# Will this change to a Trainium2 kernel pass its check?

The kernel runs 3 model parts in a row (pythia, gemma, granited) on the 8 cores of one Trainium2 chip. It is written with Tile and Bass and kept as a source tree under src/, which a build step joins into one file. The check builds it, runs it in the instruction-level simulator with the race detector on, and compares the outputs with a reference. The source before the change passes.

## The change

~~~diff
--- a/src/common/exchange.py
+++ b/src/common/exchange.py
@@ -1,6 +1,4 @@
-from concourse import mybir
-from concourse.replica_groups import get_dma_mask_from_physical, logical_to_physical_core_id
-from src.common.env import CORES, GROUPS
+from src.common.env import GROUPS
 class Round:
     def __init__(self, env, stream, outs, count):
         self.turn, self.sent = 0, {}
@@ -24,20 +22,6 @@
     def arrive(self, turn, block=False):
         sem, inc, out = self.sent.pop(turn)
         self.cc.wait_inc(sem, inc, acquire=[out], block_collective=block)
-def arms(env):
-    for arm in env.tc.SwitchCoreId([mybir.EngineType.Pool], n=128):
-        rank = arm.logical % CORES
-        first = logical_to_physical_core_id(arm.logical - rank, arm.pa.node_id)
-        mask = get_dma_mask_from_physical(arm.pa.phys, first)
-        yield rank, dict(pid=first % CORES, routing_id=arm.pa.rid, dma_engine_mask=mask)
-def to_first(env, ex, every, src):
-    sem, engines = ex.take(), {}
-    for rank, target in arms(env):
-        ex.cc.remote_dma(every[rank, :, :], src, remote_sem=sem, **target)
-        engines[rank] = bin(target["dma_engine_mask"]).count("1")
-    for rank, _ in arms(env):
-        if rank == 0:
-            ex.cc.wait_inc(sem, sum(engines.values()), acquire=[every[:, :, :]])
 def to_owners(ex, recv, part):
     ex.arrive(ex.scatter(recv[:], part[:], "R (S p) a c -> S (R p) a c"))
 
--- a/src/common/owner.py
+++ b/src/common/owner.py
@@ -1,5 +1,5 @@
-from src.common import arena, exchange, norm
-from src.common.env import ACT, ALU, BF16, CORES, F32, P
+from src.common import arena, norm
+from src.common.env import ACT, BF16, F32, P
 TOKENS = 32
 BF_AT = [arena.X, arena.X + 1280]
 KEEP_AT = [arena.X + 2560, arena.X + 5120]
@@ -34,26 +34,4 @@
     return r.unsqueeze(1).to_broadcast([P, n, TOKENS])
 def over_tokens(cols, n):
     return cols.unsqueeze(2).to_broadcast([P, n, TOKENS])
-def rows(env, y, at):
-    tiles = y.shape[1]
-    out = env.arena.sb("own_rows", [TOKENS, tiles, P], BF16, at)
-    for lo in range(0, tiles, 8):
-        n = min(8, tiles - lo)
-        ps = env.state["tp"].next("own_rows_t", [TOKENS, n, P], BF16)
-        for j in range(n):
-            env.nc.tensor.transpose(ps[:, j, :], y[:, lo + j, :], env.consts.ident[:])
-        env.nc.vector.tensor_copy(out=out[:, lo : lo + n, :], in_=ps[:])
-        yield
-    return out[:].rearrange("t k p -> t (k p)")
-class Publish:
-    def __init__(self, env, half, tiles, dest):
-        self.env, self.half, self.dest = env, half, dest
-        self.every = env.nc.dram_tensor(f"all_{dest.name}{half}", [CORES, TOKENS, tiles * P], BF16)
-    def send(self, ex, mine):
-        exchange.to_first(self.env, ex, self.every, mine)
-    def store(self):
-        out = self.dest.rearrange("(i a r p) c -> i a r p c", i=2, a=2, r=CORES)
-        for rank, _ in exchange.arms(self.env):
-            for a in range(2) if rank == 0 else ():
-                self.env.nc.gpsimd.dma_start(out=out[self.half, a], in_=self.every[:, 16 * a : 16 * a + 16, :])
 
--- /dev/null
+++ b/src/common/rank0.py
@@ -0,0 +1,41 @@
+from concourse import mybir
+from concourse.replica_groups import get_dma_mask_from_physical, logical_to_physical_core_id
+from src.common.env import BF16, CORES, P
+from src.common.owner import TOKENS
+BANK_TILES = 8
+def arms(env):
+    for arm in env.tc.SwitchCoreId([mybir.EngineType.Pool], n=128):
+        rank = arm.logical % CORES
+        first = logical_to_physical_core_id(arm.logical - rank, arm.pa.node_id)
+        mask = get_dma_mask_from_physical(arm.pa.phys, first)
+        yield rank, dict(pid=first % CORES, routing_id=arm.pa.rid, dma_engine_mask=mask)
+class Publish:
+    def __init__(self, env, half, tiles, dest):
+        self.env, self.half, self.dest = env, half, dest
+        self.every = env.nc.dram_tensor(f"all_{dest.name}{half}", [CORES, TOKENS, tiles * P], BF16)
+    def send(self, ex, y, at):
+        env, tiles = self.env, y.shape[1]
+        rows = env.arena.sb("own_rows", [TOKENS, tiles * P], BF16, at)
+        sem, total = None, 0
+        for lo in range(0, tiles, BANK_TILES):
+            n = min(BANK_TILES, tiles - lo)
+            cols = slice(P * lo, P * (lo + n))
+            ps = env.state["tp"].next("own_rows_t", [TOKENS, n, P], BF16)
+            for j in range(n):
+                env.nc.tensor.transpose(ps[:, j, :], y[:, lo + j, :], env.consts.ident[:])
+            env.nc.vector.tensor_copy(out=rows[:, cols], in_=ps[:].rearrange("t k p -> t (k p)"))
+            sem, engines = sem or ex().take(), {}
+            for rank, target in arms(env):
+                ex().cc.remote_dma(self.every[rank, :, cols], rows[:, cols], remote_sem=sem, **target)
+                engines[rank] = bin(target["dma_engine_mask"]).count("1")
+            total += sum(engines.values())
+            yield
+        for rank, _ in arms(env):
+            if rank == 0:
+                ex().cc.wait_inc(sem, total, acquire=[self.every[:, :, :]])
+    def store(self):
+        out = self.dest.rearrange("(i a r p) c -> i a r p c", i=2, a=2, r=CORES)
+        for rank, _ in arms(self.env):
+            for a in range(2) if rank == 0 else ():
+                self.env.nc.gpsimd.dma_start(out=out[self.half, a], in_=self.every[:, 16 * a : 16 * a + 16, :])
+
--- a/src/granited/layers.py
+++ b/src/granited/layers.py
@@ -1,7 +1,7 @@
 from src.common import order
 from src.granited import attention, mlp, residual
 from src.granited import config as c
-def run(env, fill, calm, buffers):
+def run(env, fill, calm, buffers, closing):
     feats = env.state["gr"]["entry"]
     last = c.LAYERS - 1
     for layer in range(last + 1):
@@ -25,5 +25,6 @@
             order.finish(keys)
         else:
             residual.store(env, ex)
+        closing(layer)
         ex.close()
 
--- a/src/schedule.py
+++ b/src/schedule.py
@@ -1,6 +1,6 @@
 from contextlib import ExitStack
 from itertools import chain
-from src.common import arena, owner
+from src.common import arena, owner, rank0
 from src.common.arena import Arena, Banks
 from src.common.consts import Consts, fetch_rows, rows_to_columns, split
 from src.common.env import Env
@@ -117,7 +117,7 @@
     step(attention[0])
     gm_owner.arrive(env)
     st["ex"].close()
-    publish = [owner.Publish(env, half, c.KT, env.outs[0]) for half in range(2)]
+    publish = [rank0.Publish(env, half, c.KT, env.outs[0]) for half in range(2)]
     gm_owner.open_round(env, "h2", gm_config.D, arena.G2, "b", [p.every for p in publish])
     gm_qkv.turn_values(env, 0)
     finish(attention[0], gm_mlp.attention_out(env, 0))
@@ -137,11 +137,7 @@
     step(middle[1])
     stream.give(arena.NT, gr_config.ENTRY_AT)
     gr_tables.fetch(env)
-    def send():
-        for half in range(2):
-            mine = yield from owner.rows(env, st[f"y0{half}"], owner.ROWS_AT)
-            publish[half].send(st["ex"], mine)
-    send = send()
+    send = chain(*(publish[half].send(lambda: st["ex"], st[f"y0{half}"], owner.ROWS_AT) for half in range(2)))
     weave(gm_mlp.gate_up(env, 0, 0), (middle[1], 3, 1), after=tick(3, 5))
     weave(gm_mlp.gate_up(env, 0, 1), (middle[1], 0, 1), (send, 0, 1))
     finish(middle[1], send)
@@ -179,20 +175,19 @@
         for base, end in ((owner.KEEP_AT[0], gr_config.SMALL_AT), (gr_config.ENTRY_AT, arena.HA), (arena.RECV, arena.RING), arena.CONSTS["gemma"]):
             env.stream.give(base, end)
         env.stream.pump()
-    def rows(half):
-        st["rows", half] = yield from owner.rows(env, st[f"y1{half}"], owner.LAST_ROWS_AT)
+    def send(half):
+        yield from publish[half].send(lambda: st["ex"], st[f"y1{half}"], owner.LAST_ROWS_AT)
     def buffers(layer):
-        if layer == 0:
+        if layer == 2:
             return []
-        publish[layer] = owner.Publish(env, layer - 1, gm_config.KT, env.outs[1])
+        publish[layer] = rank0.Publish(env, layer, gm_config.KT, env.outs[1])
         return [publish[layer].every]
-    others = [chain(rest(), rows(0)), rows(1), iter(())]
+    others = [chain(rest(), send(0)), send(1), iter(())]
     def calm(layer):
-        if layer:
-            finish(others[layer - 1])
-            publish[layer].send(st["ex"], st["rows", layer - 1])
         if layer == 2:
-            publish[1].store()
-    gr_layers.run(env, lambda layer: step(others[layer]), calm, buffers)
-    publish[2].store()
+            publish[0].store()
+    def closing(layer):
+        finish(others[layer])
+    gr_layers.run(env, lambda layer: step(others[layer]), calm, buffers, closing)
+    publish[1].store()
 
~~~

## Review

The change moves the row publishing of the owners into pieces sent while other work runs, with one semaphore per half. What do lines 1 to 60 of src/common/exchange.py show about how a round takes, counts and releases its semaphores?

~~~text
$ cat -n src/common/exchange.py | sed -n '1,60p'
1	from concourse import mybir
2	from concourse.replica_groups import get_dma_mask_from_physical, logical_to_physical_core_id
3	from src.common.env import CORES, GROUPS
4	class Round:
5	    def __init__(self, env, stream, outs, count):
6	        self.turn, self.sent = 0, {}
7	        outs = [o[tuple(slice(None) for _ in o.shape)] for o in outs]
8	        self.opened = env.tc.collective(replica_groups=GROUPS, shared_outs=outs, sems=count, stream=stream)
9	        self.cc = self.opened.__enter__()
10	    def close(self):
11	        self.opened.__exit__(None, None, None)
12	    def take(self):
13	        self.turn += 1
14	        return self.cc.sems[self.turn - 1]
15	    def _send(self, out, src, **how):
16	        sem = self.take()
17	        inc = self.cc.remote_dma_broadcast_einops(out, src, remote_sem=sem, **how)
18	        self.sent[self.turn] = (sem, inc, out)
19	        return self.turn
20	    def gather(self, out, src, pattern):
21	        return self._send(out, src, repeat=pattern)
22	    def scatter(self, out, src, pattern):
23	        return self._send(out, src, rearrange=pattern)
24	    def arrive(self, turn, block=False):
25	        sem, inc, out = self.sent.pop(turn)
26	        self.cc.wait_inc(sem, inc, acquire=[out], block_collective=block)
27	def arms(env):
28	    for arm in env.tc.SwitchCoreId([mybir.EngineType.Pool], n=128):
29	        rank = arm.logical % CORES
30	        first = logical_to_physical_core_id(arm.logical - rank, arm.pa.node_id)
31	        mask = get_dma_mask_from_physical(arm.pa.phys, first)
32	        yield rank, dict(pid=first % CORES, routing_id=arm.pa.rid, dma_engine_mask=mask)
33	def to_first(env, ex, every, src):
34	    sem, engines = ex.take(), {}
35	    for rank, target in arms(env):
36	        ex.cc.remote_dma(every[rank, :, :], src, remote_sem=sem, **target)
37	        engines[rank] = bin(target["dma_engine_mask"]).count("1")
38	    for rank, _ in arms(env):
39	        if rank == 0:
40	            ex.cc.wait_inc(sem, sum(engines.values()), acquire=[every[:, :, :]])
41	def to_owners(ex, recv, part):
42	    ex.arrive(ex.scatter(recv[:], part[:], "R (S p) a c -> S (R p) a c"))
~~~

Round.take at lines 12 to 14 indexes a fixed list of semaphores by a turn counter, and to_first waits on rank 0 for the summed engine count. In what order does src/schedule.py, from line 81 on, drive the send generator, the rounds and the other weaves?

~~~text
$ cat -n src/schedule.py | sed -n '81,160p'
81	        yield from attention
82	        py_mlp.gelu(env)
83	    weave(py_mlp.up(env), (fills := fill(), 0, 1))
84	    finish(fills)
85	    st["acc"] = acc
86	    for half in range(2):
87	        py_owner.fetch_x(env, half)
88	    def prepare():
89	        py_owner.bias(env, split(rows_to_columns(env, "common", "biases", biases), names, c.KT))
90	        yield
91	        yield from gm_tables.build(env, split(rows_to_columns(env, "gemma", "gains", gains), gm_tables.GAINS, gm_config.KT))
92	        for half in range(2):
93	            yield
94	            py_owner.residual(env, half)
95	    gm_owner.open_round(env, "h", c.D, arena.G, "a")
96	    weave(py_mlp.out(env, 0), (prepare(), 1, 1))
97	    own = st["own_chain"] = [chain(py_owner.run(env, half), gm_owner.enter(env, half)) for half in range(2)]
98	    step(own[0])
99	    def late(n):
100	        stream.paced = n >= 7
101	    weave(py_mlp.out(env, 1), (own[0], 2, 1), after=late)
102	def gemma(env):
103	    st, stream = env.state, env.stream
104	    own = st["own_chain"]
105	    finish(own[0])
106	    gm_owner.arrive(env, block=True)
107	    step(own[1])
108	    tick = lambda at, pages: lambda n: stream.tick(pages, st["mark"]) if n == at else None
109	    gm_qkv.start(env)
110	    weave(gm_qkv.run(env, 0), (own[1], 3, 1), after=tick(3, 3))
111	    attention = [gm_attention.run(env, half) for half in range(2)]
112	    values = gm_qkv.values(env, 0)
113	    step(values)
114	    step(own[1])
115	    step(attention[0])
116	    finish(values, own[1])
117	    step(attention[0])
118	    gm_owner.arrive(env)
119	    st["ex"].close()
120	    publish = [owner.Publish(env, half, c.KT, env.outs[0]) for half in range(2)]
121	    gm_owner.open_round(env, "h2", gm_config.D, arena.G2, "b", [p.every for p in publish])
122	    gm_qkv.turn_values(env, 0)
123	    finish(attention[0], gm_mlp.attention_out(env, 0))
124	    middle = [gm_owner.middle(env, half) for half in range(2)]
125	    step(middle[0])
126	    weave(gm_qkv.run(env, 1), (middle[0], 2, 1), after=tick(2, 3))
127	    values = gm_qkv.values(env, 1)
128	    step(values)
129	    step(attention[1])
130	    finish(values, middle[0])
131	    step(attention[1])
132	    stream.give(arena.G, arena.RECV)
133	    stream.tick(3, st["mark"])
134	    gm_qkv.turn_values(env, 1)
135	    finish(attention[1], gm_mlp.attention_out(env, 1))
136	    gm_owner.arrive(env, block=True)
137	    step(middle[1])
138	    stream.give(arena.NT, gr_config.ENTRY_AT)
139	    gr_tables.fetch(env)
140	    def send():
141	        for half in range(2):
142	            mine = yield from owner.rows(env, st[f"y0{half}"], owner.ROWS_AT)
143	            publish[half].send(st["ex"], mine)
144	    send = send()
145	    weave(gm_mlp.gate_up(env, 0, 0), (middle[1], 3, 1), after=tick(3, 5))
146	    weave(gm_mlp.gate_up(env, 0, 1), (middle[1], 0, 1), (send, 0, 1))
147	    finish(middle[1], send)
148	    gm_owner.arrive(env)
149	    main = gm_mlp.gate_up(env, 1, 0)
150	    step(main)
151	    stream.paced = False
152	    stream.pump(after=st["mark"])
153	    for p in publish:
154	        p.store()
155	    finish(main, gm_mlp.gate_up(env, 1, 1))
156	    st["ex"].close()
157	    gr_residual.open_entry(env)
158	    gr_tables.build(env)
159	    finish(gm_mlp.gate_up(env, 0, 2), gm_mlp.gate_up(env, 1, 2))
160	    stream.give(gm_config.GELU_AT[0], arena.G)
~~~

Lines 140 to 154 show send woven beside gate_up, and both stores issued before the round closes. What do lines 161 to 200 of src/schedule.py show about the last sends, rounds and stores?

~~~text
$ cat -n src/schedule.py | sed -n '161,200p'
161	    finish(gm_mlp.down(env, 0))
162	    st["leave"] = [gm_owner.leave(env, half) for half in range(2)]
163	    first = chain(st["leave"][0], gr_residual.enter(env))
164	    step(first)
165	    keys = gr_attention.turn_keys(env, 0)
166	    weave(gm_mlp.down(env, 1), (first, 2, 1), (keys, 0, 1))
167	    finish(keys)
168	    step(st["leave"][1])
169	    stream.give(owner.LAST_ROWS_AT + 4608, arena.END)
170	    stream.give(arena.HA, gr_config.KT_AT)
171	    stream.pump()
172	    finish(first)
173	    st["ex"].close()
174	def granited(env):
175	    st = env.state
176	    publish = {}
177	    def rest():
178	        yield from st["leave"][1]
179	        for base, end in ((owner.KEEP_AT[0], gr_config.SMALL_AT), (gr_config.ENTRY_AT, arena.HA), (arena.RECV, arena.RING), arena.CONSTS["gemma"]):
180	            env.stream.give(base, end)
181	        env.stream.pump()
182	    def rows(half):
183	        st["rows", half] = yield from owner.rows(env, st[f"y1{half}"], owner.LAST_ROWS_AT)
184	    def buffers(layer):
185	        if layer == 0:
186	            return []
187	        publish[layer] = owner.Publish(env, layer - 1, gm_config.KT, env.outs[1])
188	        return [publish[layer].every]
189	    others = [chain(rest(), rows(0)), rows(1), iter(())]
190	    def calm(layer):
191	        if layer:
192	            finish(others[layer - 1])
193	            publish[layer].send(st["ex"], st["rows", layer - 1])
194	        if layer == 2:
195	            publish[1].store()
196	    gr_layers.run(env, lambda layer: step(others[layer]), calm, buffers)
197	    publish[2].store()
~~~

The closing hook is to be called in src/granited/layers.py before ex.close. What order of fill, calm, store and close does that file have now?

~~~text
$ cat -n src/granited/layers.py | sed -n '1,40p'
1	from src.common import order
2	from src.granited import attention, mlp, residual
3	from src.granited import config as c
4	def run(env, fill, calm, buffers):
5	    feats = env.state["gr"]["entry"]
6	    last = c.LAYERS - 1
7	    for layer in range(last + 1):
8	        keys = attention.turn_keys(env, layer + 1) if layer < last else iter(())
9	        def wait(turns=0):
10	            order.step(keys, turns)
11	            fill(layer)
12	        ex = residual.open_round(env, layer, buffers(layer))
13	        key, value = attention.queries(env, layer, feats)
14	        if layer == 0:
15	            residual.own_entry(env)
16	        calm(layer)
17	        mix = attention.run(env, layer, key, value)
18	        residual.add(env, mlp.attention_out(env, layer, ex, mix, wait), c.RESIDUAL)
19	        feats = residual.share(env, ex, (layer, "g_m"))
20	        wait()
21	        residual.add(env, mlp.run(env, layer, ex, feats, wait), c.RESIDUAL / 2)
22	        if layer < last:
23	            feats = residual.share(env, ex, (layer + 1, "g_a"))
24	            wait(4)
25	            order.finish(keys)
26	        else:
27	            residual.store(env, ex)
28	        ex.close()
~~~

The rows tile is placed at owner.ROWS_AT or owner.LAST_ROWS_AT. Which offsets and neighbours does src/common/owner.py give for these two constants?

~~~text
$ cat -n src/common/owner.py | sed -n '1,60p'
1	from src.common import arena, exchange, norm
2	from src.common.env import ACT, ALU, BF16, CORES, F32, P
3	TOKENS = 32
4	BF_AT = [arena.X, arena.X + 1280]
5	KEEP_AT = [arena.X + 2560, arena.X + 5120]
6	SQ_AT, T_AT, H_AT, R_AT = (arena.X + 7680 + n for n in (0, 1280, 3840, 5120))
7	ROWS_AT = arena.X + 13312
8	X_ROWS_AT = [arena.X + 13312, arena.X + 18432]
9	LAST_ROWS_AT = arena.G2 + 7168
10	def sum_tokens(env, recv):
11	    tiles = recv.shape[2] // P
12	    pieces = []
13	    for lo, n in ((0, (tiles + 1) // 2), ((tiles + 1) // 2, tiles // 2)):
14	        ps = env.state["att"].next("own_sum", [P, n, TOKENS])
15	        for j in range(n):
16	            for a in range(2):
17	                env.state["mark"] = env.nc.tensor.matmul(ps[:, j, 16 * a : 16 * a + 16], lhsT=recv[:, a, P * (lo + j) : P * (lo + j + 1)], rhs=env.consts.token[:], start=True, stop=True)
18	        pieces.append((ps, lo, n))
19	    return pieces
20	def squares(env, pieces, tiles):
21	    sq = env.arena.sb("own_sq", [P, tiles, TOKENS], BF16, SQ_AT)
22	    for src, lo, n in pieces:
23	        env.nc.scalar.activation(out=sq[:, lo : lo + n, :], in_=src[:, 0:n], func=ACT.Square)
24	    return sq
25	def token_rstd(env, sq, eps):
26	    nc, tiles = env.nc, sq.shape[1]
27	    ps = env.state["tp"].next("own_ms", [P, TOKENS])
28	    for k in range(tiles):
29	        nc.tensor.matmul(ps[:], lhsT=env.consts.ones[:], rhs=sq[:, k, :], start=k == 0, stop=k == tiles - 1)
30	    r = env.arena.sb("own_r", [P, 3, TOKENS], F32, R_AT)
31	    norm.rstd(env, r[:, 0], ps[:], tiles * P, eps, r[:, 1:3])
32	    return r[:, 0]
33	def over_tiles(r, n):
34	    return r.unsqueeze(1).to_broadcast([P, n, TOKENS])
35	def over_tokens(cols, n):
36	    return cols.unsqueeze(2).to_broadcast([P, n, TOKENS])
37	def rows(env, y, at):
38	    tiles = y.shape[1]
39	    out = env.arena.sb("own_rows", [TOKENS, tiles, P], BF16, at)
40	    for lo in range(0, tiles, 8):
41	        n = min(8, tiles - lo)
42	        ps = env.state["tp"].next("own_rows_t", [TOKENS, n, P], BF16)
43	        for j in range(n):
44	            env.nc.tensor.transpose(ps[:, j, :], y[:, lo + j, :], env.consts.ident[:])
45	        env.nc.vector.tensor_copy(out=out[:, lo : lo + n, :], in_=ps[:])
46	        yield
47	    return out[:].rearrange("t k p -> t (k p)")
48	class Publish:
49	    def __init__(self, env, half, tiles, dest):
50	        self.env, self.half, self.dest = env, half, dest
51	        self.every = env.nc.dram_tensor(f"all_{dest.name}{half}", [CORES, TOKENS, tiles * P], BF16)
52	    def send(self, ex, mine):
53	        exchange.to_first(self.env, ex, self.every, mine)
54	    def store(self):
55	        out = self.dest.rearrange("(i a r p) c -> i a r p c", i=2, a=2, r=CORES)
56	        for rank, _ in exchange.arms(self.env):
57	            for a in range(2) if rank == 0 else ():
58	                self.env.nc.gpsimd.dma_start(out=out[self.half, a], in_=self.every[:, 16 * a : 16 * a + 16, :])
~~~

The round receives a fixed number of semaphores named count. Where in src are rounds opened, and where are their counts and the publish buffers given?

~~~text
$ grep -rnE 'Round\(|open_round|\.every|ROWS_AT|own_rows|Publish|SMALL_AT|ENTRY_AT' src
src/pythia/owner.py:9:    xo = env.state[f"py_xo{half}"] = env.arena.sb(f"xo{half}", [owner.TOKENS, c.D], BF16, owner.X_ROWS_AT[half])
src/schedule.py:95:    gm_owner.open_round(env, "h", c.D, arena.G, "a")
src/schedule.py:120:    publish = [owner.Publish(env, half, c.KT, env.outs[0]) for half in range(2)]
src/schedule.py:121:    gm_owner.open_round(env, "h2", gm_config.D, arena.G2, "b", [p.every for p in publish])
src/schedule.py:138:    stream.give(arena.NT, gr_config.ENTRY_AT)
src/schedule.py:142:            mine = yield from owner.rows(env, st[f"y0{half}"], owner.ROWS_AT)
src/schedule.py:169:    stream.give(owner.LAST_ROWS_AT + 4608, arena.END)
src/schedule.py:179:        for base, end in ((owner.KEEP_AT[0], gr_config.SMALL_AT), (gr_config.ENTRY_AT, arena.HA), (arena.RECV, arena.RING), arena.CONSTS["gemma"]):
src/schedule.py:183:        st["rows", half] = yield from owner.rows(env, st[f"y1{half}"], owner.LAST_ROWS_AT)
src/schedule.py:187:        publish[layer] = owner.Publish(env, layer - 1, gm_config.KT, env.outs[1])
src/schedule.py:188:        return [publish[layer].every]
src/gemma/owner.py:4:def open_round(env, name, width, at, stream, others=()):
src/gemma/owner.py:8:    env.state["ex"] = exchange.Round(env, stream, [recv, *gm[name], *others], 4 + len(others))
src/common/owner.py:7:ROWS_AT = arena.X + 13312
src/common/owner.py:8:X_ROWS_AT = [arena.X + 13312, arena.X + 18432]
src/common/owner.py:9:LAST_ROWS_AT = arena.G2 + 7168
src/common/owner.py:39:    out = env.arena.sb("own_rows", [TOKENS, tiles, P], BF16, at)
src/common/owner.py:42:        ps = env.state["tp"].next("own_rows_t", [TOKENS, n, P], BF16)
src/common/owner.py:48:class Publish:
src/common/owner.py:51:        self.every = env.nc.dram_tensor(f"all_{dest.name}{half}", [CORES, TOKENS, tiles * P], BF16)
src/common/owner.py:53:        exchange.to_first(self.env, ex, self.every, mine)
src/common/owner.py:58:                self.env.nc.gpsimd.dma_start(out=out[self.half, a], in_=self.every[:, 16 * a : 16 * a + 16, :])
src/granited/layers.py:12:        ex = residual.open_round(env, layer, buffers(layer))
src/granited/config.py:9:ENTRY_AT = NT + 16384
src/granited/config.py:13:SMALL_AT, SMALL_END = X + 13312, X + 23552
src/granited/tables.py:7:        self.env, self.places, self.at = env, {}, c.SMALL_AT
src/granited/residual.py:26:class LayerRound(exchange.Round):
src/granited/residual.py:36:    every = env.state["entry"] = env.arena.sb("gr_entry", [P, CORES, c.KT, 16], BF16, c.ENTRY_AT)
src/granited/residual.py:37:    env.state["ex"] = exchange.Round(env, "c", [recv, every], 3)
src/granited/residual.py:38:def open_round(env, layer, others=()):
src/granited/residual.py:45:    env.state["ex"] = LayerRound(env, f"g{layer % 2}", [*outs, *others], 4 + len(others))
src/granited/residual.py:91:    rows = a.sb("gr_rows", [c.B, c.KT, P], BF16, c.ENTRY_AT)
~~~

The constants place rows at arena.X + 13312 and arena.G2 + 7168, and gr SMALL_AT is X + 13312 too. What does src/granited/residual.py show in LayerRound and share?

~~~text
$ cat -n src/granited/residual.py | sed -n '1,80p'
1	from concourse import bass
2	from src.common import arena, exchange, norm
3	from src.common.env import ACT, ALU, BF16, CORES, F32, P
4	from src.granited import config as c
5	class Feats:
6	    def __init__(self, gained, raw):
7	        self.gained, self.raw = gained, raw
8	def enter(env):
9	    nc, a, st = env.nc, env.arena, env.state["gr"]
10	    own = st["small"].tile("entry", [P, c.KT, 16], BF16)
11	    nc.vector.tensor_copy(out=own[:], in_=env.state["y10"][:, 0 : c.KT, 0:16])
12	    every, ex = env.state["entry"], env.state["ex"]
13	    sent = ex.gather(every[:], own[:], "R f k t -> S f R k t")
14	    yield
15	    ex.arrive(sent, block=True)
16	    raw = every[:, 0:2].rearrange("f r k p -> f k r p")
17	    gained = a.sb("gr_x0g", [P, c.KT, 2, 16], BF16, c.X0_AT)
18	    gain = st["cols"][:, 0 : c.KT].unsqueeze(2).unsqueeze(3).to_broadcast([P, c.KT, 2, 16])
19	    nc.vector.tensor_tensor(out=gained[:], in0=raw, in1=gain, op=ALU.mult)
20	    st["entry"] = Feats(lambda k: gained[:, k].rearrange("f r p -> f (r p)"), raw)
21	def own_entry(env):
22	    st = env.state["gr"]
23	    st["x"] = st["small"].tile("x", [P, c.OWN, c.B], F32)
24	    mine = env.state["entry"][:, 0:2, bass.ds(env.nc.vector.partition_id() * c.OWN, c.OWN), :]
25	    env.nc.vector.tensor_copy(out=st["x"][:].rearrange("f k (r p) -> f r k p", r=2), in_=mine)
26	class LayerRound(exchange.Round):
27	    def __init__(self, env, stream, outs, count):
28	        super().__init__(env, stream, outs, count)
29	        self.outs = iter(outs)
30	    def share(self, src, pattern):
31	        out = next(self.outs)
32	        self.arrive(self.gather(out[:], src[:], pattern))
33	        return out
34	def open_entry(env):
35	    recv = env.state["recv"] = env.arena.sb("recv", [P, 2, 2304], BF16, arena.RECV)
36	    every = env.state["entry"] = env.arena.sb("gr_entry", [P, CORES, c.KT, 16], BF16, c.ENTRY_AT)
37	    env.state["ex"] = exchange.Round(env, "c", [recv, every], 3)
38	def open_round(env, layer, others=()):
39	    last = layer == c.LAYERS - 1
40	    shapes = [(2,), (2, c.OWN), (c.FF // P,), (c.OWN,) if last else (2, c.OWN)]
41	    at, outs = c.ROUND_AT, []
42	    for n, shape in enumerate(shapes):
43	        outs.append(env.arena.sb(f"gr_all{n}", [P, CORES, *shape, c.B], BF16, at))
44	        at += 2048 if n else 1024
45	    env.state["ex"] = LayerRound(env, f"g{layer % 2}", [*outs, *others], 4 + len(others))
46	    return env.state["ex"]
47	def add(env, acc, scale):
48	    st = env.state["gr"]
49	    env.nc.vector.scalar_tensor_tensor(out=st["x"][:], in0=acc[:], scalar=scale, in1=st["x"][:], op0=ALU.mult, op1=ALU.add)
50	def share(env, ex, gain):
51	    nc, st = env.nc, env.state["gr"]
52	    pay = st["small"].tile("pay", [P, 2, c.OWN, c.B], BF16)
53	    at = st["gains"][gain]
54	    for j in range(c.OWN):
55	        nc.vector.tensor_scalar_mul(out=pay[:, 0, j, :], in0=st["x"][:, j, :], scalar1=st["cols"][:, at + j : at + j + 1])
56	    nc.scalar.copy(out=pay[:, 1], in_=st["x"][:])
57	    every = ex.share(pay, "R f g k t -> S f R g k t")
58	    return Feats(lambda k: every[:, k // c.OWN, 0, k % c.OWN, :], every[:, :, 1])
59	def squares(env, feats):
60	    sq = env.state["gr"]["small"].tile("sq", [P, c.KT, c.B], BF16)
61	    raw = feats.raw
62	    out = sq[:].rearrange("f k (r p) -> f k r p", r=2) if raw.shape[1] == c.KT else sq[:].rearrange("f (r k) t -> f r k t", k=c.OWN)
63	    env.nc.vector.tensor_tensor(out=out, in0=raw, in1=raw, op=ALU.mult)
64	    env.state["gr"]["sq"] = sq
65	def token_rstd(env):
66	    nc, st = env.nc, env.state["gr"]
67	    ps = env.state["tp"].next("gr_ms", [P, c.B])
68	    for k in range(c.KT):
69	        nc.tensor.matmul(ps[:], lhsT=env.consts.ones[:], rhs=st["sq"][:, k, :], start=k == 0, stop=k == c.KT - 1)
70	    r = st["small"].tile("rstd", [P, c.B], F32)
71	    norm.rstd(env, r[:], ps[:], c.D, c.EPS, st["small"].tile("rstd_tmp", [P, 2, c.B], F32))
72	    return r
73	def row_totals(env):
74	    st = env.state["gr"]
75	    st["totals"] = env.state["tp"].next("gr_totals", [c.B, 1])
76	    for k in range(c.KT):
77	        env.nc.tensor.matmul(st["totals"][:], lhsT=st["sq"][:, k, :], rhs=env.consts.ones[:, 0:1], start=k == 0, stop=k == c.KT - 1)
78	def row_rstd(env):
79	    nc, st = env.nc, env.state["gr"]
80	    r = st["small"].tile("row_rstd", [P, 4], F32)
~~~

The changed sends issue several remote_dma on one semaphore and one wait for the sum. Where in lib/concourse are remote_dma, wait_inc, collective and sems defined?

~~~text
$ grep -rnE 'def (remote_dma|wait_inc|collective|sems|remote_dma_broadcast|SwitchCoreId)|class .*Collective' lib/concourse
(library or docs, not printed)
~~~

LayerRound takes four share semaphores plus one per publish buffer, and the grep pointed to lib/concourse/tile.py, lines 603, 727 and 1108. What does the context do from line 603 on, on entry, sems and waits?

~~~text
$ cat -n lib/concourse/tile.py | sed -n '603,682p'
(library or docs, not printed)
~~~

The same grep gave wait_inc at line 727 of lib/concourse/tile.py. How does it record the acquired tensors and the expected count, and may it be issued once after many sends?

~~~text
$ cat -n lib/concourse/tile.py | sed -n '683,762p'
(library or docs, not printed)
~~~

The same grep gave the ring of semaphore slots at line 2110 of lib/concourse/tile.py. How are slots sized and handed out when rounds change from 4 and 5 semaphores to 5 and 4?

~~~text
$ cat -n lib/concourse/tile.py | sed -n '2100,2160p'
(library or docs, not printed)
~~~

Line 183 of src/schedule.py places rows at LAST_ROWS_AT, G2 plus 7168. Which offsets does src/granited/config.py give for its rounds and tiles there?

~~~text
$ cat -n src/granited/config.py | sed -n '1,40p'
1	from src.common.arena import G2, HA, NT, X
2	LAYERS, B, D, HEADS, HD, PAST, FF = 3, 32, 2048, 4, 64, 256, 512
3	KT = D // 128
4	OWN = KT // 8
5	EPS = 1e-5
6	SCALE = 0.125
7	RESIDUAL = 0.5
8	RUN = 256
9	ENTRY_AT = NT + 16384
10	ROUND_AT = G2
11	KT_AT = HA + 9216
12	X0_AT = X + 7680
13	SMALL_AT, SMALL_END = X + 13312, X + 23552
14	EIGHT = ("core_a", "core_b", "hbm")
15	SHARD = {
16	    "granited_w_q": (None, None, EIGHT),
17	    "granited_w_k": (None, None, EIGHT),
18	    "granited_w_v": (None, None, EIGHT),
19	    "granited_k_past": (None, None, EIGHT, None, None),
20	    "granited_v_past": (None, None, EIGHT, None, None),
21	    "granited_w_o": (None, None, EIGHT),
22	    "granited_w_gate": (None, None, EIGHT),
23	    "granited_w_up": (None, None, EIGHT),
24	    "granited_w_down": (None, None, EIGHT),
25	}
~~~

ROUND_AT is G2, where four tiles of 1024 plus three times 2048 end at 7168. Layer 2 opens stream g0 again and its ready signal waits for the publish slot of layer 0, on which arms other than rank 0 announce nothing; the padding text at tile.py line 759 covers arms that announce less.

## Verdict

1. The change cuts each publish send into pieces of up to 8 tiles on one semaphore, and moves the gemma sends from layers 1 and 2 to layers 0 and 1.
2. Count: formerly one remote_dma per core was followed by its wait. Now total sums the mask bits of each piece, and wait_inc follows the last one. Half 1 takes its own semaphore.
3. Semaphore supply: Round opens 4 plus the buffers, and layers 0 and 1 now have one buffer each. closing(layer) finishes the generator before ex.close (layers.py line 28), so take and wait stay in one round.
4. Slots: stores can follow a retaking of the slot. The ready signal of the taker waits for announced arrivals, and the join pads smaller arms (tile.py lines 603 to 631 and 759).
5. Bytes: the rows of the gemma sends lie at G2 + 7168; the round tiles end there, at 1024 + 3 x 2048. Pieces use disjoint columns.
6. Banks: the yields stand where owner.rows had them, so the turns of tp are unchanged.
7. The weightiest risk is the store of half 0 in layer 2, after stream g0 reopens; its count was already met.
8. Open: the shape limits of remote_dma for strided DRAM rows, and its source release per piece, were not read; both are likely harmless.

Forecast: passes.

## The check

~~~text
tile_stack_pythia_gemma_granited.py: 30 modules, 1519 lines
Relative error of output 0 in the simulator: 4.062e-03
Relative error of output 1 in the simulator: 6.366e-03
Relative error of output 2 in the simulator: 7.547e-03
1 passed
~~~

## What the pass rests on

The check passed with all three outputs within tolerance. The wait of rank 0 counts each piece through total. Which failure appears when the wait counts the last piece alone, while three pieces per half raise the same semaphore?

The line total += sum(engines.values()) makes the one wait_inc of Publish.send announce the increments of each piece that raised the semaphore. With a plain assignment, the wait announces the last piece alone. Increments of earlier pieces can then meet the count, so the stores of rank 0 may read all columns of every before the later pieces have landed. The announced count also falls behind the real one for later users of the slot.

~~~diff
--- a/src/common/rank0.py
+++ b/src/common/rank0.py
@@ -28,7 +28,7 @@
             for rank, target in arms(env):
                 ex().cc.remote_dma(self.every[rank, :, cols], rows[:, cols], remote_sem=sem, **target)
                 engines[rank] = bin(target["dma_engine_mask"]).count("1")
-            total += sum(engines.values())
+            total = sum(engines.values())
             yield
         for rank, _ in arms(env):
             if rank == 0:
~~~

The build should pass and the simulator run should stop with a SemaphoreRace from the race detector on a publish semaphore of rank 0, worker 1, since increments of different pieces can meet the shortened count.

~~~text
tile_stack_pythia_gemma_granited.py: 30 modules, 1519 lines
E   concourse.bass_interp.WorkerRaceCondition: Worker process crashed during simulation: 1 (exit code 1)
E   Worker 1 raised bass_rust.SemaphoreRace: Pool (I-20063) waits for semaphore $117 collective_0_88 >= 112, which can be met by core 0 (I-2914) (incremented it to 32), core 0 (I-3074) (incremented it to 48), core 0 (I-3228) (incremented it to 64), core 5 (I-2913) (incremented it to 72), core 5 (I-3073) (incremented it to 80), core 4 (I-2912) (incremented it to 88), core 5 (I-3227) (incremented it to 96), core 3 (I-2917) (incremented it to 112) and also by core 6 (I-3070) (incremented it to 216), core 1 (I-3075) (incremented it to 232), core 6 (I-3224) (incremented it to 240), core 1 (I-3229) (incremented it to 256), core 2 (I-2916) (incremented it to 272), core 2 (I-3076) (incremented it to 288), core 2 (I-3230) (incremented it to 304): on hardware the wait may pass after either.
1 failed
~~~

## Why

In src/common/rank0.py, each core sends its rows to rank 0 in pieces that all raise one semaphore. Publish.send adds the mask bits of every piece to total, and rank 0 announces total in one wait_inc that acquires every. The changed kernel passed with this sum. With total cut to the last piece's count, the build succeeded and worker 1 raised SemaphoreRace: a Pool wait for collective_0_88 >= 112 could be met by different increments. The runs do not isolate the call of closing before ex.close, the placement of the rows or the later stores. In these runs, the publish wait held where its announced count covered all sends on its semaphore, one per core before the change and several after it, and failed where it covered the last piece alone.

Read before the verdict: src/common/exchange.py:1-60, src/schedule.py:81-160, src/schedule.py:161-200, src/granited/layers.py:1-40, src/common/owner.py:1-60, src/granited/residual.py:1-80, lib/concourse/tile.py:603-682, lib/concourse/tile.py:683-762, lib/concourse/tile.py:2100-2160, src/granited/config.py:1-40.
